# Will this change to a Trainium2 kernel pass its check?

The kernel runs 3 model parts in a row (persimmon, moonl, qwen317) on the 8 cores of one Trainium2 chip. It is written with Tile and Bass and kept as a source tree under src/, which a build step joins into one file. The check builds it, runs it in the instruction-level simulator with the race detector on, and compares the outputs with a reference. The source before the change passes.

## The change

~~~diff
--- a/src/common/exchange.py
+++ b/src/common/exchange.py
@@ -1,4 +1,6 @@
 from contextlib import contextmanager
+from concourse import mybir
+from concourse.replica_groups import get_cc_xor_peer_info
 CORES = 8
 ALL = [list(range(CORES))]
 class Exchange:
@@ -20,4 +22,23 @@
         self.send(dst, src, repeat="R p k i -> S p R k i")
     def stack_rows(self, dst, src):
         self.send(dst, src, repeat="R p n -> S (R p) n")
+    def to_first(self, pages):
+        sem = self.call.sems[self.used]
+        self.used += 1
+        for arm in self.job.tc.SwitchCoreId([mybir.EngineType.Pool], n=128):
+            rank = arm.logical % CORES
+            first = arm.logical - rank
+            if rank:
+                peer = get_cc_xor_peer_info(arm.logical, rank)
+                to = dict(pid=peer.peer_pid, routing_id=peer.peer_routing_id, dma_engine_mask=peer.peer_dma_mask)
+                for page, rows in pages:
+                    self.call.remote_dma(page[16 * rank : 16 * rank + 16, :], rows, remote_sem=sem, **to)
+            else:
+                masks = [get_cc_xor_peer_info(first + r, r).peer_dma_mask for r in range(1, CORES)]
+                count = len(pages) * sum(m.bit_count() for m in masks)
+                self.call.wait_inc(sem, count, acquire=[page[:] for page, _ in pages])
+    def store(self, out, pages, tiles):
+        for t, (page, rows) in zip(tiles, pages):
+            self.job.sp.dma_start(out[128 * t : 128 * t + 16, :], rows)
+            self.job.sp.dma_start(out[128 * t + 16 : 128 * t + 128, :], page[16:, :])
 
--- a/src/moonl/tail.py
+++ b/src/moonl/tail.py
@@ -8,8 +8,7 @@
     job.touch(res)
     marks, read = fold(job, received, n, WIDTH, banks, res[:], out[:n, :])
     job.result([out, *(getattr(m, f"recv{t}") for t in HALVES[half])], [*marks, read])
-def store(job, t):
-    leaf, at = getattr(job.mem, f"leaf{t}"), 16 * (t % 3)
-    job.exchange.stack_rows(leaf[:], getattr(job.mem, f"yrows{t // 3}")[at : at + 16, :])
-    job.sp.dma_start(job.outs[1][128 * t : 128 * t + 128, :], leaf[:])
+def pages(job, tiles):
+    m = job.mem
+    return [(getattr(m, f"leaf{t}"), getattr(m, f"yrows{t // 3}")[16 * (t % 3) : 16 * (t % 3) + 16, :]) for t in tiles]
 
--- a/src/persimmon/tail.py
+++ b/src/persimmon/tail.py
@@ -1,6 +1,6 @@
 from src.common.fold import fold
 from src.common.order import hold
-from src.persimmon.config import HALVES, WIDTH
+from src.persimmon.config import HALVES, TILES, WIDTH
 ROWS = 48
 def rows_out(job, half, banks):
     m = job.mem
@@ -12,8 +12,7 @@
     marks, read = fold(job, received, ROWS, WIDTH, banks, res, rows, bias)
     job.result([rows, *received], [*marks, read])
     return marks
-def store(job, t):
-    page, rows = getattr(job.mem, f"page{t}"), getattr(job.mem, f"rows{t // 3}")
-    job.exchange.stack_rows(page[:], rows[16 * (t % 3) : 16 * (t % 3) + 16, :])
-    job.sp.dma_start(job.outs[0][128 * t : 128 * t + 128, :], page[:])
+def pages(job):
+    m = job.mem
+    return [(getattr(m, f"page{t}"), getattr(m, f"rows{t // 3}")[16 * (t % 3) : 16 * (t % 3) + 16, :]) for t in range(TILES)]
 
--- a/src/schedule.py
+++ b/src/schedule.py
@@ -67,7 +67,6 @@
                 with job.section():
                     advance(steps, 1)
                     normed = p_middle.norm_rows(job, 0, own[0], m.ring(0, 1, 7))
-                    advance(steps, 2)
                     p_middle.flip_half(job, 0, normed, (m.banks[0], m.banks[1]))
                 x.gather(m.gathered0[:], m.flipped0[:])
             with job.section():
@@ -179,8 +178,9 @@
         with job.section():
             own, _ = m_enter.flip(job, 1, m.middle_normed, normed, "moonl_g_m", (m.banks[4], m.banks[5]))
         x.gather(m.tokens1[:], own[:])
-        for t in range(6):
-            p_tail.store(job, t)
+        x.to_first(p_tail.pages(job))
+        with job.tc.If(job.rank < 1):
+            x.store(job.outs[0], p_tail.pages(job), range(6))
         job.act.preload_act_table_set("silu_and_others")
         for half in range(2):
             with job.section():
@@ -211,14 +211,12 @@
         m_tail.rows_out(job, 1, m.ring(6, 7))
     x.stack_rows(narrow(received[5]), m.yrows1[16:32, :])
     down(1, 2)
-    for t in (3, 4):
-        m_tail.store(job, t)
+    x.to_first(m_tail.pages(job, (3, 4)))
     with job.section():
         normed = q_enter.pick(job, m.recv5, q_banks)
     with job.section():
         m_tail.rows_out(job, 0, m.ring(6, 7))
-    for t in range(3):
-        m_tail.store(job, t)
+    x.to_first(m_tail.pages(job, range(3)))
     with job.section():
         keep(job, m.banks[5], 4)
         q_enter.flip(job, normed, flip_bank)
@@ -234,14 +232,16 @@
     p_plan.place(job.mem)
     m_plan.place(job.mem)
     q_plan.place(job.mem)
-    m = job.mem
+    m, x = job.mem, job.exchange
     gathers = [m.gathered0, m.gathered1, m.tokens0, m.tokens1, m.latent0, m.latent1]
     pages = numbered(m, "page", range(6)) + numbered(m, "leaf", range(5))
     with job.tc.manual_schedule():
         opening = persimmon_opening(job)
-        with job.exchange.block([t[:] for t in numbered(m, "recv", range(6)) + gathers + pages], sends=43):
+        with x.block([t[:] for t in numbered(m, "recv", range(6)) + gathers + pages], sends=35):
             persimmon_attention_up(job, opening)
             gate_up = moonl_attention(job, *persimmon_down_moonl_entry(job))
             moonl_down_qwen317(job, gate_up)
-        job.sp.dma_start(job.outs[2][:, :], m.y3[:])
+            with job.tc.If(job.rank < 1):
+                x.store(job.outs[1], m_tail.pages(job, range(5)), range(5))
+                job.sp.dma_start(job.outs[2][:, :], m.y3[:])
 
~~~

## Review

The change replaces stack_rows stores by to_first with a shared semaphore and a store on rank 0. src/schedule.py from its start: in which order do the sections and sends run before the change?

~~~text
$ cat -n src/schedule.py | sed -n '1,80p'
1	from src.common.attend import advance, finish
2	from src.common.warm import keep
3	from src.moonl import attention as m_attention
4	from src.moonl import config as m_config
5	from src.moonl import enter as m_enter
6	from src.moonl import middle as m_middle
7	from src.moonl import mlp as m_mlp
8	from src.moonl import plan as m_plan
9	from src.moonl import project as m_project
10	from src.moonl import tail as m_tail
11	from src.persimmon import attention as p_attention
12	from src.persimmon import middle as p_middle
13	from src.persimmon import mlp as p_mlp
14	from src.persimmon import opening as p_opening
15	from src.persimmon import plan as p_plan
16	from src.persimmon import tail as p_tail
17	from src.qwen317 import attend as q_attend
18	from src.qwen317 import enter as q_enter
19	from src.qwen317 import finish as q_finish
20	from src.qwen317 import plan as q_plan
21	from src.qwen317 import prepare as q_prepare
22	from src.qwen317 import project as q_project
23	def numbered(m, name, numbers):
24	    return [getattr(m, f"{name}{i}") for i in numbers]
25	def sender(job):
26	    return lambda tile: getattr(job.mem, f"send{tile % 3}")
27	def persimmon_opening(job):
28	    m, x = job.mem, job.exchange
29	    with x.block([m.first0[:], m.first1[:]], sends=2):
30	        with job.section():
31	            opening = p_opening.Opening(job)
32	            opening.norm(0)
33	        x.gather(m.first0[:], m.flipped0[:])
34	        with job.section():
35	            opening.norm(1)
36	        x.gather(m.first1[:], m.flipped1[:])
37	    with job.section():
38	        opening.spread(p_plan.VECTORS + m_plan.VECTORS + q_plan.VECTORS)
39	        opening.arrange(0)
40	        opening.projections(range(2))
41	    return opening
42	def persimmon_projections(job, opening):
43	    with job.section():
44	        opening.projections(range(2, 5))
45	        steps = p_attention.begin(job).tiles(range(6), sender(job))
46	        advance(steps, 2)
47	        opening.all(5)
48	        m_plan.load_projections(job, [opening.full[5]])
49	        opening.finish(4)
50	        opening.flip(3, 5)
51	        opening.begin(5)
52	        advance(steps, 2)
53	        opening.flip(4, 7)
54	        advance(steps, 1)
55	        opening.finish(5)
56	        advance(steps, 1)
57	        opening.flip(5, 7)
58	        opening.close(7)
59	    return steps
60	def persimmon_attention_up(job, opening):
61	    m, x = job.mem, job.exchange
62	    received = numbered(m, "recv", range(6))
63	    own, steps = opening.own, persimmon_projections(job, opening)
64	    if True:
65	        for t in range(6):
66	            if t == 4:
67	                with job.section():
68	                    advance(steps, 1)
69	                    normed = p_middle.norm_rows(job, 0, own[0], m.ring(0, 1, 7))
70	                    advance(steps, 2)
71	                    p_middle.flip_half(job, 0, normed, (m.banks[0], m.banks[1]))
72	                x.gather(m.gathered0[:], m.flipped0[:])
73	            with job.section():
74	                _, rows, copies = finish(steps)
75	                job.result([rows], copies)
76	            x.scatter(received[t][:], rows[:])
77	        assert next(steps, None) is None
78	        up = p_mlp.Up(job)
79	        with job.section():
80	            up.blocks(0, range(0, 1))
~~~

Lines 65 to 77 show the order before the change: at t equal to 4 one advance of 1, norm_rows, an advance of 2, flip_half, then finish. The earlier lines covered src/schedule.py only to line 80 and did not show the old store loop. The file from line 160 to line 239: where do the stores of both models stand, and what comes after the last send inside the block?

~~~text
$ cat -n src/schedule.py | sed -n '160,239p'
160	        for t in range(5):
161	            with job.section():
162	                _, rows, copies = finish(steps)
163	                job.result([rows], copies)
164	            x.scatter(narrow(received[t]), narrow(rows))
165	            if t == 3:
166	                with job.section():
167	                    normed = m_middle.norm_rows(job, 0, m.ring(0, 1))
168	        assert next(steps, None) is None
169	        with job.section():
170	            q_prepare.clear(job, [attention.read])
171	            job.key_marks = [None] * 8
172	            q_prepare.flip_keys(job, range(8), m.ring(2, 3))
173	            own, _ = m_enter.flip(job, 0, m.middle_normed, normed, "moonl_g_m", (m.banks[4], m.banks[5]))
174	        x.gather(m.tokens0[:], own[:])
175	        with job.section():
176	            normed = m_middle.norm_rows(job, 1, m.ring(0, 1))
177	            q_prepare.flip_keys(job, range(8, 16), m.ring(2, 3))
178	        gate_up = m_mlp.GateUp(job)
179	        with job.section():
180	            own, _ = m_enter.flip(job, 1, m.middle_normed, normed, "moonl_g_m", (m.banks[4], m.banks[5]))
181	        x.gather(m.tokens1[:], own[:])
182	        for t in range(6):
183	            p_tail.store(job, t)
184	        job.act.preload_act_table_set("silu_and_others")
185	        for half in range(2):
186	            with job.section():
187	                full = gate_up.blocks(half, range(m_config.HIDDEN_BLOCKS))
188	                job.result([getattr(m, f"tokens{half}")], [full])
189	                if half:
190	                    q_plan.load_values(job, [full])
191	                    q_prepare.tables(job)
192	                    job.act.preload_act_table_set("natural_log_exp_and_others")
193	                else:
194	                    q_plan.load_weights(job, [projected])
195	                    q_plan.load_small(job, [projected])
196	    return gate_up
197	def moonl_down_qwen317(job, gate_up):
198	    m, x = job.mem, job.exchange
199	    received = numbered(m, "recv", range(6))
200	    narrow = lambda t: t[:, : m_config.WIDTH]
201	    banks, q_banks, flip_bank = m.ring(0, 1, 2, 3), m.ring(0, 1, 2, 3), m.banks[4]
202	    def down(*tiles):
203	        for t in tiles:
204	            rows = sender(job)(t)
205	            with job.section():
206	                copies, _ = m_mlp.down(job, t, rows, banks, gate_up.ready)
207	                job.result([rows], copies)
208	            x.scatter(narrow(received[t]), narrow(rows))
209	    down(4, 3, 0)
210	    with job.section():
211	        m_tail.rows_out(job, 1, m.ring(6, 7))
212	    x.stack_rows(narrow(received[5]), m.yrows1[16:32, :])
213	    down(1, 2)
214	    for t in (3, 4):
215	        m_tail.store(job, t)
216	    with job.section():
217	        normed = q_enter.pick(job, m.recv5, q_banks)
218	    with job.section():
219	        m_tail.rows_out(job, 0, m.ring(6, 7))
220	    for t in range(3):
221	        m_tail.store(job, t)
222	    with job.section():
223	        keep(job, m.banks[5], 4)
224	        q_enter.flip(job, normed, flip_bank)
225	        q_project.project(job, m.banks[5])
226	        scored = q_attend.scores(job, m.banks[6], flip_bank)
227	        softened = q_attend.soften(job, m.banks[6], scored)
228	        mixed = q_attend.values(job, m.banks[7], flip_bank, softened)
229	        q_finish.product(job, mixed, q_banks, m.y3)
230	    x.stack_rows(m.recv4[:], m.y3[:])
231	    with job.section():
232	        q_finish.total(job, m.recv4, q_banks)
233	def run(job):
234	    p_plan.place(job.mem)
235	    m_plan.place(job.mem)
236	    q_plan.place(job.mem)
237	    m = job.mem
238	    gathers = [m.gathered0, m.gathered1, m.tokens0, m.tokens1, m.latent0, m.latent1]
239	    pages = numbered(m, "page", range(6)) + numbered(m, "leaf", range(5))
~~~

The schedule shows the order of sends, not how a send works. src/common/exchange.py whole: how are the semaphores taken, and which calls underlie a send?

~~~text
$ cat -n src/common/exchange.py | sed -n '1,40p'
1	from contextlib import contextmanager
2	CORES = 8
3	ALL = [list(range(CORES))]
4	class Exchange:
5	    def __init__(self, job):
6	        self.job, self.call, self.used = job, None, 0
7	    @contextmanager
8	    def block(self, buffers, sends):
9	        with self.job.tc.collective(replica_groups=ALL, sems=sends, shared_outs=buffers) as self.call:
10	            self.used = 0
11	            yield
12	    def send(self, dst, src, **pattern):
13	        sem = self.call.sems[self.used]
14	        self.used += 1
15	        count = self.call.remote_dma_broadcast_einops(dst, src, remote_sem=sem, **pattern)
16	        self.call.wait_inc(sem, count, acquire=[dst])
17	    def scatter(self, dst, src):
18	        self.send(dst, src, rearrange="R (S i) n -> S (R i) n")
19	    def gather(self, dst, src):
20	        self.send(dst, src, repeat="R p k i -> S p R k i")
21	    def stack_rows(self, dst, src):
22	        self.send(dst, src, repeat="R p n -> S (R p) n")
~~~

Lines 12 to 16 of src/common/exchange.py show one semaphore per send and a wait_inc on each core; schedule lines give no view of the library. Hazards opened: the to_first count, pages overlaid by other tiles, the If on rank, and banks after the dropped advance. Where are remote_dma, wait_inc, SwitchCoreId and get_cc_xor_peer_info defined?

~~~text
$ grep -rnE 'def (remote_dma|wait_inc|SwitchCoreId|collective|get_cc_xor_peer_info|remote_dma_broadcast_einops|If|manual_schedule)\b' lib/concourse
(library or docs, not printed)
~~~

No placement has been shown yet. src/moonl/plan.py from its start: where are the leaves and yrows placed, and which tiles share those bytes and in which phases?

~~~text
$ cat -n src/moonl/plan.py | sed -n '1,80p'
1	import concourse.bass as bass
2	import numpy as np
3	from src.common import attend
4	from src.common.arena import BF16, F32
5	EIGHT, FOUR = ("core_a", "core_b", "hbm"), ("core_a", "core_b")
6	SHARDS = {
7	    "moonl_w_q": (None, FOUR),
8	    "moonl_w_lift": (None, FOUR),
9	    "moonl_w_o": (FOUR, None),
10	    "moonl_w_gate": (None, EIGHT),
11	    "moonl_w_up": (None, EIGHT),
12	    "moonl_w_down": (EIGHT, None),
13	}
14	VECTORS = [f"moonl_{n}" for n in ("g_a", "g_c", "g_m")]
15	def place(mem):
16	    put = mem.place
17	    put("tokens0", (128, 8, 12, 48), BF16, 24576, (5, 9))
18	    put("tokens1", (128, 8, 12, 32), BF16, 33792, (5, 9))
19	    put("latent0", (128, 8, 4, 48), BF16, 39936, (5, 7))
20	    put("latent1", (128, 8, 4, 32), BF16, 43008, (5, 7))
21	    put("v2", (128, 5, 256), BF16, 45056, (7, 8))
22	    put("krT", (128, 5, 128), BF16, 47616, (7, 8))
23	    put("wq2", (128, 12, 384), BF16, 49152, (1, 7))
24	    put("wkv", (128, 12, 448), BF16, 58368, (1, 7))
25	    put("wlift", (128, 3, 512), BF16, 69120, (1, 7))
26	    put("wgu", (128, 12, 1024), BF16, 73728, (5, 9))
27	    put("wo2", (128, 2, 1536), BF16, 98304, (5, 8))
28	    put("wdn2", (128, 4, 1536), BF16, 139264, (7, 10))
29	    put("qnT", (128, 2, 5, 128), BF16, 151552, (7, 8))
30	    put("knT", (128, 2, 5, 128), BF16, 154112, (7, 8))
31	    put("hid2T", (128, 4, 5, 128), BF16, 151552, (9, 10))
32	    put("res20", (48, 1536), F32, 156672, (8, 11))
33	    put("res21", (32, 1536), F32, 164864, (8, 11))
34	    attend.place(mem, "m_", 173056, (8, 8))
35	    put("own0", (128, 12, 48), BF16, 193536, (5, 10))
36	    put("ownlat0", (128, 4, 48), BF16, 194688, (5, 10))
37	    put("own1", (128, 12, 32), BF16, 195072, (5, 10))
38	    put("ownlat1", (128, 4, 32), BF16, 195840, (5, 10))
39	    put("entry_normed", (48, 1536), BF16, 156672, (6, 7))
40	    put("middle_normed", (48, 1536), BF16, 130048, (8, 9))
41	    put("lat32", (48, 128), F32, 104448, (5, 7))
42	    put("latn", (48, 512), BF16, 104960, (5, 7))
43	    put("room3", (128, 8), F32, 210816, (5, 11))
44	    put("own_angles", (48, 2, 2, 32), BF16, 210848, (1, 7))
45	    put("angles2", (128, 2, 5, 32), BF16, 211104, (1, 7))
46	    put("odd_flag", (128, 1), F32, 211744, (0, 8))
47	    put("qrT", (128, 5, 128), BF16, 122880, (7, 8))
48	    put("wide_angles", (128, 2, 5, 128), BF16, 176896, (5, 7))
49	    put("latp", (128, 3, 5, 128), BF16, 173056, (7, 7))
50	    put("qt", (128, 384), F32, 135424, (7, 7))
51	    put("qx", (128, 384), F32, 136960, (7, 7))
52	    put("qraw", (128, 384), BF16, 138496, (7, 7))
53	    put("yrows0", (48, 1536), BF16, 103424, (10, 11))
54	    put("yrows1", (32, 1536), BF16, 177152, (10, 11))
55	    for t in range(5):
56	        put(f"leaf{t}", (128, 1536), BF16, 90112 + 3072 * (t - 3) if t > 2 else 139264 + 3072 * t, (10, 11) if t > 2 else (11, 11))
57	    for i in range(2):
58	        put(f"turn2_{i}", (128, 5, 128), F32, 124160 + 2560 * i, (7, 7))
59	        put(f"silu{i}", (128, 384), F32, 134144 + 1536 * i, (9, 9))
60	def load_projections(job, after):
61	    m, ins, load = job.mem, job.ins, job.stream.load
62	    job.touch(m.wq2, m.wkv, m.wlift, m.angles2, m.own_angles, m.odd_flag)
63	    odd = job.rank % 2
64	    by_block = lambda name: ins[f"moonl_{name}"].rearrange("(k p) c -> p k c", p=128)
65	    job.wkv_mark = load(m.wkv[:], by_block("w_kv"), after)
66	    job.wq2_marks = []
67	    for h in range(2):
68	        for first, width, at in ((0, 128, 128 * h), (128, 64, 256 + 64 * h)):
69	            src = by_block("w_q")[:, :, bass.ds(odd * 192 + (192 * h + first), width)]
70	            job.wq2_marks.append(load(m.wq2[:, :, at : at + width], src, after))
71	    job.wlift_mark = load(m.wlift[:], by_block("w_lift")[:, :, bass.ds(odd * 256, 512)], after)
72	    job.angle2_marks = []
73	    for j, n in enumerate(("cos", "sin")):
74	        src = ins[f"moonl_{n}"]
75	        job.angle2_marks.append(load(m.angles2[:, j], src.rearrange("(t p) c -> p t c", p=128)))
76	        for t in range(5):
77	            half, at = t // 3, 16 * (t % 3)
78	            own = src[bass.ds(job.rank * 16 + 128 * t, 16), :]
79	            job.angle2_marks.append(load(m.own_angles[at : at + 16, half, j, :], own))
80	    flags = job.nc.inline_tensor(np.repeat(np.array([[1.0], [0.0]], np.float32), 128, axis=1), name="odd_flags")
~~~

The preceding lines placed Moonl tiles only; the Persimmon placements that share bytes with page and leaf are unseen. src/persimmon/plan.py: which tiles use the bytes from 49152 to 73728?

~~~text
$ cat -n src/persimmon/plan.py | sed -n '1,80p'
1	import concourse.bass as bass
2	from src.common import attend
3	from src.common.arena import BF16, F32
4	EIGHT = ("core_a", "core_b", "hbm")
5	SHARDS = {
6	    **{f"persimmon_w_{n}": (None, EIGHT) for n in ("q", "k", "v", "up")},
7	    **{f"persimmon_b_{n}": (EIGHT,) for n in ("q", "k", "v", "up")},
8	    **{f"persimmon_w_{n}": (EIGHT, None) for n in ("o", "down")},
9	}
10	VECTORS = [f"persimmon_{n}" for n in ("g_m", "b_m", "b_up")]
11	def place(mem):
12	    put = mem.place
13	    put("first0", (128, 8, 16, 48), BF16, 0, (0, 0))
14	    put("first1", (128, 8, 16, 48), BF16, 12288, (0, 0))
15	    put("gathered0", (128, 8, 16, 48), BF16, 24576, (1, 4))
16	    put("gathered1", (128, 8, 16, 48), BF16, 36864, (1, 4))
17	    put("hT", (128, 16, 768), BF16, 24576, (0, 0))
18	    for i in range(6):
19	        put(f"recv{i}", (128, 2048), BF16, 4096 * i, (1, 11))
20	    put("wqkv", (128, 3, 16, 256), BF16, 49152, (0, 0))
21	    put("wup", (128, 16, 1024), BF16, 73728, (0, 4))
22	    put("wdn", (128, 8, 2048), BF16, 106496, (0, 6))
23	    put("wo", (128, 2, 2048), BF16, 139264, (0, 2))
24	    put("qkT", (128, 4, 768), BF16, 147456, (1, 2))
25	    put("v", (128, 6, 256), BF16, 153600, (0, 2))
26	    put("hidT", (128, 8, 6, 128), BF16, 139264, (3, 6))
27	    for i in range(2):
28	        put(f"qk{i}", (128, 8, 64), F32, 156672 + 2048 * i, (0, 0))
29	        put(f"turned{i}", (128, 8, 64), F32, 160768 + 2048 * i, (0, 0))
30	        put(f"squares{i}", (128, 8, 64), F32, 164864 + 2048 * i, (0, 0))
31	        put(f"crossed{i}", (128, 8, 32), F32, 168960 + 1024 * i, (0, 0))
32	        put(f"qkr{i}", (128, 512), BF16, 171008 + 1024 * i, (0, 0))
33	        put(f"qk_sums{i}", (128, 16), F32, 192256 + 64 * i, (0, 0))
34	    put("turn_a", (128, 6, 2, 64), F32, 186112, (0, 0))
35	    put("turn_b", (128, 6, 2, 32), F32, 189184, (0, 0))
36	    put("angles", (128, 2, 6, 16), BF16, 177792, (0, 0))
37	    put("head_gain", (128, 2, 64), F32, 183744, (0, 0))
38	    put("small_rows", (1, 896), BF16, 184256, (0, 0))
39	    put("norm_cols16", (128, 2, 16), BF16, 179968, (0, 0))
40	    put("norm_cols", (128, 2, 16), F32, 180032, (0, 0))
41	    put("qkv_bias", (128, 768), BF16, 190720, (0, 0))
42	    put("normed0", (48, 2048), BF16, 147456, (0, 0))
43	    put("normed1", (48, 2048), BF16, 173056, (0, 0))
44	    put("table32", (128, 560), F32, 181248, (0, 0))
45	    put("vec_rows", (128, 128), BF16, 183488, (0, 0))
46	    put("res0", (48, 2048), F32, 156672, (1, 5))
47	    put("res1", (48, 2048), F32, 164864, (1, 7))
48	    for i in range(2):
49	        put(f"relu{i}", (128, 384), F32, 151552 + 1536 * i, (3, 4))
50	    attend.place(mem, "p_", 173056, (1, 2))
51	    for i in range(3):
52	        put(f"send{i}", (128, 2048), BF16, 181248 + 4096 * i, (1, 11))
53	    put("flipped0", (128, 16, 48), BF16, 193536, (0, 4))
54	    put("flipped1", (128, 16, 48), BF16, 195072, (0, 4))
55	    put("rows0", (48, 2048), BF16, 196608, (0, 11))
56	    put("rows1", (48, 2048), BF16, 200704, (0, 11))
57	    for t in range(6):
58	        put(f"page{t}", (128, 2048), BF16, 49152 + 4096 * t, (9, 9))
59	    put("table16", (128, 560), BF16, 204800, (0, 11))
60	    put("vec_cols", (128, 128), F32, 205920, (0, 11))
61	    put("bias_rows", (33, 2048), BF16, 206432, (0, 7))
62	    put("ones", (33, 128), BF16, 211776, (0, 7))
63	    put("room", (128, 32), F32, 210528, (0, 11))
64	    put("room2", (128, 32), F32, 210656, (0, 11))
65	    put("eps", (128, 2), F32, 210784, (0, 11))
66	def load_inputs(job):
67	    m, ins, load = job.mem, job.ins, job.stream.load
68	    job.touch(m.wqkv, m.norm_cols16)
69	    cols = ((j, ins[f"persimmon_{n}"].rearrange("(p k) -> p k", k=16)) for j, n in enumerate(("g_a", "b_a")))
70	    job.norm_cols_marks = [load(m.norm_cols16[:, j, :], src) for j, src in cols]
71	    job.wqkv_marks = [[], []]
72	    for part in range(2):
73	        for j, n in enumerate("qkv"):
74	            w = ins[f"persimmon_w_{n}"].rearrange("(p k) c -> p k c", k=16)
75	            ks = slice(8 * part, 8 * part + 8)
76	            job.wqkv_marks[part].append(load(m.wqkv[:, j, ks, :], w[:, ks, :]))
77	def load_rows(job, batch):
78	    m, ins, at = job.mem, job.ins, 0
79	    job.touch(m.small_rows, m.angles)
80	    for n in ("b_q", "b_k", "b_v", "g_qn", "g_kn"):
~~~

The Persimmon lines do not cover qwen317 tiles. src/qwen317/plan.py: does any qwen317 tile overlap leaf0 to leaf4 or yrows0 and yrows1 while the postponed stores still read them?

~~~text
$ cat -n src/qwen317/plan.py | sed -n '1,70p'
1	import numpy as np
2	from src.common.arena import BF16, F32
3	EIGHT = ("core_a", "core_b", "hbm")
4	SHARDS = {
5	    **{f"qwen317_w_{n}": (None, EIGHT) for n in "qkv"},
6	    **{f"qwen317_{n}_past": (None, EIGHT, None, None) for n in "kv"},
7	    "qwen317_w_o": (EIGHT, None),
8	}
9	VECTORS = ["qwen317_g_a"]
10	def place(mem):
11	    put = mem.place
12	    put("kcache", (128, 16, 512), BF16, 106496, (7, 11))
13	    put("wqkv3", (128, 16, 512), BF16, 57344, (10, 11))
14	    put("wo3", (128, 2, 2048), BF16, 49152, (10, 11))
15	    put("vcache", (128, 16, 4, 128), BF16, 73728, (10, 11))
16	    put("spread_q", (128, 16, 32), BF16, 98304, (9, 11))
17	    put("spread_p", (128, 4, 16, 32), BF16, 99328, (9, 11))
18	    put("gain3", (32, 2, 128), BF16, 206432, (8, 11))
19	    put("angles3", (32, 2, 64), BF16, 206944, (8, 11))
20	    put("turn3", (32, 2, 2, 128), F32, 207200, (8, 11))
21	    put("pick", (32, 2), F32, 209248, (8, 11))
22	    put("x3", (16, 2048), BF16, 173056, (11, 11))
23	    put("h3", (16, 2048), BF16, 122880, (11, 11))
24	    put("y3", (16, 2048), BF16, 126976, (11, 11))
25	    put("h3T", (128, 16, 32), BF16, 131072, (11, 11))
26	    put("qk3", (32, 2, 128), F32, 132096, (11, 11))
27	    put("v3", (32, 128), F32, 133120, (11, 11))
28	    put("turned3", (32, 2, 128), F32, 133632, (11, 11))
29	    put("crossed3", (32, 2, 128), F32, 134656, (11, 11))
30	    put("junk3", (32, 128), F32, 135680, (11, 11))
31	    put("qkr3", (32, 2, 128), BF16, 136192, (11, 11))
32	    put("stats3", (32, 16), F32, 136704, (11, 11))
33	    put("p3", (32, 512), BF16, 136768, (11, 11))
34	    put("mix3", (32, 128), F32, 137792, (11, 11))
35	    put("mixr3", (32, 128), BF16, 138304, (11, 11))
36	    put("mixT3", (128, 32), BF16, 138560, (11, 11))
37	def load_keys(job, parts, after):
38	    m = job.mem
39	    job.touch(m.kcache)
40	    src = job.ins["qwen317_k_past"].rearrange("b o (p j) e -> p (b o) (j e)", j=4)
41	    for i in parts:
42	        job.kcache_marks[i] = job.stream.load(m.kcache[:, 4 * i : 4 * i + 4, :], src[:, 4 * i : 4 * i + 4], after)
43	def load_values(job, after):
44	    m = job.mem
45	    job.touch(m.vcache)
46	    src = job.ins["qwen317_v_past"].rearrange("b o (p j) e -> p (b o) j e", j=4)
47	    job.vcache_marks = [job.stream.load(m.vcache[:, 4 * i : 4 * i + 4], src[:, 4 * i : 4 * i + 4], after) for i in range(4)]
48	def load_weights(job, after):
49	    m, load = job.mem, job.stream.load
50	    job.touch(m.wqkv3, m.wo3)
51	    job.wqkv3_marks = []
52	    for n, at, width in (("q", 0, 256), ("k", 256, 128), ("v", 384, 128)):
53	        w = job.ins[f"qwen317_w_{n}"].rearrange("(k p) c -> p k c", p=128)
54	        job.wqkv3_marks.append(load(m.wqkv3[:, :, at : at + width], w, after))
55	    wo = job.ins["qwen317_w_o"].rearrange("(k p) c -> p k c", p=128)
56	    job.wo3_mark = load(m.wo3[:], wo, after)
57	def load_small(job, after):
58	    m, ins, load = job.mem, job.ins, job.stream.load
59	    job.touch(m.gain3, m.angles3, m.pick)
60	    job.small3_marks = []
61	    for j, n in enumerate(("g_qn", "g_kn")):
62	        g = ins[f"qwen317_{n}"].rearrange("(o c) -> o c", o=1).broadcast_to([32, 128])
63	        job.small3_marks.append(load(m.gain3[:, j, :], g, after))
64	    for j, n in enumerate(("cos", "sin")):
65	        job.small3_marks.append(load(m.angles3[:, j, :], ins[f"qwen317_{n}"].broadcast_to([32, 64]), after))
66	    pick = job.nc.inline_tensor((np.arange(32)[:, None] % 2 == np.arange(2)[None, :]).astype(np.float32), name="pick")
67	    job.small3_marks.append(load(m.pick[:], pick[:, :], after))
~~~

Open next is the dropped advance: which steps and banks does src/common/attend.py tie to one advance?

~~~text
$ cat -n src/common/attend.py | sed -n '1,80p'
1	from concourse import mybir
2	from src.common.arena import BF16, F32
3	from src.common.order import Ring, Slot, hold
4	from src.common.warm import keep
5	Op, Act = mybir.AluOpType, mybir.ActivationFunctionType
6	AX = mybir.AxisListType
7	def place(mem, prefix, at, phases):
8	    for i in range(2):
9	        mem.place(f"{prefix}probs{i}", (128, 768), BF16, at + 1536 * i, phases)
10	        mem.place(f"{prefix}probsT{i}", (128, 768), BF16, at + 3072 + 1536 * i, phases)
11	        mem.place(f"{prefix}mixT{i}", (128, 256), BF16, at + 6144 + 512 * i, phases)
12	    mem.place(f"{prefix}soft_room", (128, 8), F32, at + 7168, phases)
13	def advance(steps, n):
14	    for _ in range(n):
15	        assert next(steps) is None
16	def finish(steps):
17	    while (done := next(steps)) is None:
18	        pass
19	    return done
20	class Unit:
21	    def __init__(self, tile, head):
22	        self.tile, self.head, self.keys = tile, head, 128 * (tile + 1)
23	class Attention:
24	    def __init__(self, job, view):
25	        m = job.mem
26	        self.job, self.view = job, view
27	        self.score_banks = Ring([m.banks[0:2], m.banks[2:4]])
28	        self.flip_banks, self.mix_bank = m.ring(4, 5), m.banks[6]
29	        self.out_banks, self.late_banks = m.ring(7), m.ring(7, 0, 1, 2, 3)
30	        pair = lambda name: Ring([Slot(getattr(m, f"{view.prefix}{name}{i}")) for i in range(2)])
31	        self.probs, self.flips, self.mixes = pair("probs"), pair("probsT"), pair("mixT")
32	        self.room = getattr(m, f"{view.prefix}soft_room")
33	        self.rooms = Ring([self.room[:, 2 * i : 2 * i + 2] for i in range(4)])
34	        self.chunks, self.copies = [], []
35	    def tiles(self, tiles, send):
36	        units = [Unit(t, h) for t in tiles for h in range(self.view.heads)]
37	        n = len(units)
38	        for i in range(-2, n + 1):
39	            keep(self.job, self.out_banks.items[0], self.view.fillers.get(i, 0))
40	            if i + 2 < n:
41	                self.scores(units[i + 2])
42	            if 0 <= i + 1 < n:
43	                self.soften(units[i + 1])
44	            if 0 <= i < n:
45	                self.flip(units[i])
46	            if i >= 1:
47	                self.mix(units[i - 1])
48	            done = [self.output(self.out_banks) for _ in range(min(self.view.chunks_a_step, len(self.chunks)))]
49	            if i >= 1 and units[i - 1].head == self.view.heads - 1:
50	                self.collect(units[i - 1], send(units[i - 1].tile))
51	            yield done[-1] if done else None
52	        while self.chunks:
53	            yield self.output(self.late_banks)
54	    def scores(self, u):
55	        job, pe = self.job, self.job.pe
56	        u.banks = self.score_banks.next()
57	        u.pair = u.banks[0].pair
58	        job.touch(u.pair, job.mem.table16, *self.view.operands[0])
59	        hold(pe, u.banks[0].free, u.banks[1].free, *self.view.score_marks(u.tile))
60	        for start in range(0, u.keys, 512):
61	            stop = min(start + 512, u.keys)
62	            terms = self.view.score_terms(u.head, u.tile, slice(start, stop))
63	            for j, (q, k) in enumerate(terms):
64	                ends = stop < u.keys and j == len(terms) - 1
65	                pe.matmul(u.pair[:, start:stop], q, k, start=j == 0, stop=ends)
66	        u.scored = job.P.tick(pe.matmul(u.pair[:, u.keys - 128 : u.keys], job.ident, job.causal, start=False, stop=True))
67	    def soften(self, u):
68	        job = self.job
69	        u.probs, room = self.probs.next(), self.rooms.next()
70	        top, u.total = room[:, 0:1], room[:, 1:2]
71	        job.touch(u.pair, self.room, u.probs.t)
72	        u.p, s = u.probs.t[:, : u.keys], u.pair[:, : u.keys]
73	        hold(job.dve, u.scored)
74	        maxed = job.V.tick(job.dve.tensor_reduce(top, s, AX.X, Op.max, negate=True))
75	        hold(job.act, maxed, u.probs.free)
76	        u.exped = job.A.tick(job.act.activation(u.p, s, Act.Exp, bias=top, accum_out=u.total))
77	        u.banks[0].free = u.banks[1].free = u.exped
78	    def flip(self, u):
79	        job, dve, pe = self.job, self.job.dve, self.job.pe
80	        hold(dve, u.exped)
~~~

Lines 27, 38 to 56 and 77 show that one step scores unit i+2 in the pair of banks 0-1 or 2-3 and that soften, one step later, renews the free mark of that pair (line 77); flip_half on banks 0 and 1 could thus meet live scores. With 4 heads unit 22 of 24 in banks 0-1 is softened in the kept advance. src/persimmon/middle.py: which marks and banks do norm_rows and flip_half pass on?

~~~text
$ cat -n src/persimmon/middle.py | sed -n '1,45p'
1	from concourse import mybir
2	from src.common.flip import flip_rows
3	from src.common.fold import fold
4	from src.common.norms import layer_stats
5	from src.common.order import hold
6	from src.common.tables import column
7	from src.persimmon.config import BLOCKS, EPS, WIDTH
8	Op = mybir.AluOpType
9	ROWS = 48
10	def norm_rows(job, half, own, banks):
11	    m, dve = job.mem, job.dve
12	    rows, res = getattr(m, f"rows{half}"), getattr(m, f"res{half}")
13	    received = [getattr(m, f"recv{3 * half + j}") for j in range(3)]
14	    job.touch(res, rows, m.room2, m.ones, m.bias_rows)
15	    hold(job.pe, job.bias_row_marks[0], job.ones_ready)
16	    hold(dve, *own)
17	    bias = m.ones[0:1, :], m.bias_rows[0:1, :]
18	    marks, read = fold(job, received, ROWS, WIDTH, banks, rows, res, bias)
19	    hold(dve, *marks)
20	    parts = [res[:, 512 * i : 512 * i + 512] for i in range(4)]
21	    mean, scale, ready = layer_stats(job, parts, EPS, m.room2[:ROWS, :])
22	    hold(dve, ready)
23	    job.result(received, [read])
24	    return job.V.tick(dve.tensor_scalar(rows[:], res[:], mean, scale, Op.subtract, Op.mult))
25	def flip_half(job, half, normed, banks):
26	    m = job.mem
27	    rows, out = getattr(m, f"rows{half}"), getattr(m, f"flipped{half}")
28	    job.touch(rows, m.vec_cols)
29	    block = lambda k: rows[:, 128 * k : 128 * k + 128]
30	    gain, bias = (lambda k: column(job, "persimmon_g_m", k)), (lambda k: column(job, "persimmon_b_m", k))
31	    marks, _ = flip_rows(job, block, ROWS, BLOCKS, banks, out, gain, bias, (normed,))
32	    job.result([out], marks)
~~~

Line 31 passes the mark of norm_rows to flip_rows, and the steps of the dropped advance pass nothing to it. Whether the banks are held is decided in flip_rows, imported from src/common/flip.py at line 2. Does flip_rows hold the free mark of banks 0 and 1 and the mark normed?

~~~text
$ cat -n src/common/flip.py | sed -n '1,45p'
1	from concourse import mybir
2	from src.common.order import hold
3	Op, Act = mybir.AluOpType, mybir.ActivationFunctionType
4	def flip_rows(job, block, rows, blocks, banks, out, gain, bias=None, wait=()):
5	    pe, half, marks = job.pe, (blocks + 1) // 2, []
6	    job.touch(job.mem.table16)
7	    hold(pe, *wait)
8	    for which, bank in enumerate(banks):
9	        ks = range(half) if which == 0 else range(half, blocks)
10	        job.touch(bank.pair)
11	        hold(pe, bank.free)
12	        for at, k in enumerate(ks):
13	            last = pe.transpose(bank.b16[:, rows * at : rows * at + rows], block(k), job.ident[:rows, :rows])
14	        full = job.P.tick(last)
15	        hold(job.dve if which else job.act, full)
16	        for at, k in enumerate(ks):
17	            piece = bank.b16[:, rows * at : rows * at + rows]
18	            if which == 0:
19	                last = job.act.activation(out[:, k, :], piece, Act.Identity, bias=bias(k) if bias else 0.0, scale=gain(k))
20	            elif bias:
21	                last = job.dve.tensor_scalar(out[:, k, :], piece, gain(k), bias(k), Op.mult, Op.add)
22	            else:
23	                last = job.dve.tensor_scalar(out[:, k, :], piece, gain(k), None, Op.mult)
24	        bank.free = (job.V if which else job.A).tick(last)
25	        marks.append(bank.free)
26	    return marks, full
~~~

Lines 7 and 11 of src/common/flip.py hold Pe on normed and on each bank's free mark, which line 24 renews, so flip_rows keeps its banks without the dropped advance. The changed stores write the three outputs on rank 0 alone. Which lines under src/ name the outputs and the value of HEADS?

~~~text
$ grep -rnE 'outs|OUT|Output|out_specs|output|shard|num_cores|replic|CoreId|mesh|HEADS =|HEADS,|TILES =' src
src/main.py:6:def input_shard_spec():
src/main.py:8:def tile_stack_persimmon_moonl_qwen317_kernel(tc, ins, outs):
src/main.py:9:    schedule.run(Job(tc, ins, outs))
src/moonl/config.py:2:HEADS, PLAIN, TURNED, VALUE = 2, 128, 64, 128
src/moonl/tail.py:14:    job.sp.dma_start(job.outs[1][128 * t : 128 * t + 128, :], leaf[:])
src/moonl/project.py:4:from src.moonl.config import BLOCKS, HALVES, HEADS, LATENT_BLOCKS, PLAIN, SCALE, TILES
src/moonl/attention.py:4:from src.moonl.config import HEADS, TURNED, VALUE
src/moonl/attention.py:6:    prefix, heads, chunks, chunks_a_step = "m_", HEADS, 3, 2
src/schedule.py:246:        job.sp.dma_start(job.outs[2][:, :], m.y3[:])
src/common/tables.py:6:OUT_OF_SIGHT = -1e30
src/common/tables.py:13:    table[:, P : 2 * P] = np.where(np.arange(P)[:, None] >= np.arange(P)[None, :], 0.0, OUT_OF_SIGHT)
src/common/exchange.py:9:        with self.job.tc.collective(replica_groups=ALL, sems=sends, shared_outs=buffers) as self.call:
src/common/job.py:7:    def __init__(self, tc, ins, outs):
src/common/job.py:8:        self.tc, self.nc, self.ins, self.outs = tc, tc.nc, ins, outs
src/common/attend.py:48:            done = [self.output(self.out_banks) for _ in range(min(self.view.chunks_a_step, len(self.chunks)))]
src/common/attend.py:53:            yield self.output(self.late_banks)
src/common/attend.py:111:    def output(self, banks):
src/persimmon/config.py:2:HEADS, HEAD, TURN = 4, 64, 16
src/persimmon/tail.py:18:    job.sp.dma_start(job.outs[0][128 * t : 128 * t + 128, :], page[:])
src/persimmon/attention.py:4:    prefix, heads, chunks, chunks_a_step = "p_", HEADS, 4, 1
src/build.py:1:"""Joins the modules under src/ into the graded kernel file: python src/build.py [output file].
~~~

Src/persimmon/config.py line 2 gives HEADS as 4, so unit 22 closes the bank hazard; those lines did not show how outputs are declared or whether each core's copy is compared. The earlier grep pointed to lib/concourse/replica_groups.py line 551: which peer and which engine mask does get_cc_xor_peer_info return?

~~~text
$ cat -n lib/concourse/replica_groups.py | sed -n '500,579p'
(library or docs, not printed)
~~~

Lines 551 to 565 compute the mask from the same pair core and xor that both ends name, so sender and receiver count the same mask. Still open: which cores' outputs are compared, and how the If's join orders its stores. Does the check pass with these open?

## Verdict

1. Change: to_first sends pages and leaves to rank 0 alone, two If blocks store there, and one advance of 2 goes.
2. Advance: Persimmon has 4 heads, hence 24 units. Tile 3 finishes at step 20 (attend.py 38-56); the kept advance softens unit 22 in banks 0-1, and unit 23 holds 2-3. flip.py 7 and 11 hold normed and bank.free. Closed.
3. Semaphores: 43 - 6 - 5 + 3 = 35. Both ends take the mask from the same core and xor (replica_groups.py 560-563), and each call of to_first takes its own semaphore, which all its pages share. Closed for the count.
4. Pages over wq2, wkv, wlift: a send follows tokens1, which needs attention rows of rank 0. Leaves 0-2 over wdn2 follow rows_out(0), leaves 3-4 over wgu follow rows_out(1), and both need rank 0's down tiles. Likely closed.
5. Late stores: leaf0-2 end at 139264 + 9216 = 148480; leaf3-4 take 90112 to 96256; vcache ends at 90112, yrows0 at 106496, yrows1 at 180224. The qwen317 plan does not cross them. Closed.
6. Open: wo3 and wqkv3 lie over pages, and the If's join was not read; outputs of ranks 1 to 7 stay unwritten. The latter weighs most; likely only rank 0 is compared.

Forecast: passes.

## The check

~~~text
tile_stack_persimmon_moonl_qwen317.py: 39 modules, 1824 lines
Relative error of output 0 in the simulator: 3.856e-03
Relative error of output 1 in the simulator: 5.331e-03
Relative error of output 2 in the simulator: 5.075e-03
1 passed
~~~

## What the pass rests on

The check passed with all three outputs near 4e-03 to 5e-03, which does not show why. The acquire list of wait_inc in to_first is the candidate, since the rank 0 stores read pages filled by peers. Where in lib/ is remote_wait_inc documented, with the instructions that wait for an announced arrival?

~~~text
$ grep -rnE 'def remote_wait_inc|remote_wait_inc\(|remote_wait_inc`' lib/concourse/bass.py
(library or docs, not printed)
~~~

The match in lib/concourse/bass.py at lines 848 to 853 is a wrapper that forwards to a Rust part, so it lists no waiting instructions; tile.py lines 737 to 742 name accesses of the acquired buffers. Which lines of lib/concourse/tile.py say what becomes of a shared buffer that no wait_inc acquires?

~~~text
$ grep -rnE 'acquire|not announced|unannounced' lib/concourse/tile.py
(library or docs, not printed)
~~~

Those lines, with lib/concourse/tile.py line 629, say that wait_inc declares data ready through its acquire or acquire_for_writing list, and that the token alone does not imply it. Each list given to to_first starts with page0, leaf3 or leaf0. Does the store of page0, first on sp, fail once the first buffer of each list is not acquired?

On rank 0, wait_inc in to_first announces the arrivals of seven peers, and its acquire list makes the sp stores that read the pages wait for them. All buffers of one list share one count, so leaving out a later one could be hidden by the wait of an earlier store on sp; the first is left out instead. The store of page0[16:] then likely starts while its bytes still hold the weights placed from 49152, wq2 among them, and is refused as a read of bytes last written through another tensor.

~~~diff
--- a/src/common/exchange.py
+++ b/src/common/exchange.py
@@ -36,7 +36,7 @@
             else:
                 masks = [get_cc_xor_peer_info(first + r, r).peer_dma_mask for r in range(1, CORES)]
                 count = len(pages) * sum(m.bit_count() for m in masks)
-                self.call.wait_inc(sem, count, acquire=[page[:] for page, _ in pages])
+                self.call.wait_inc(sem, count, acquire=[page[:] for page, _ in pages[1:]])
     def store(self, out, pages, tiles):
         for t, (page, rows) in zip(tiles, pages):
             self.job.sp.dma_start(out[128 * t : 128 * t + 16, :], rows)
~~~

Bad read: the check should stop in the simulator on core 0 (worker 1) at the sp read of page0 rows 16 to 127, potentially conflicting with a tensor placed there before, likely wq2; RaceCondition is the less likely outcome.

~~~text
tile_stack_persimmon_moonl_qwen317.py: 39 modules, 1824 lines
E   concourse.bass_interp.WorkerFailure: Worker process crashed during simulation: 1 (exit code 1)
E   Worker 1 raised RuntimeError: Attempt to read data for sbuf tensor timed_kernel/page0_158 (id: 67) accessed memory that's potentially conflicting with
E     - timed_kernel/wq2_177 (debug: Some(OpDebugInfo(OpDebugInfoData { op_name: None, tensorizer_id: None, filename: Some("tile_stack_persimmon_moonl_qwen317.py"), lineno: Some(56), bass_funcname: Some("common_arena__Arena.place"), kernel_name: Some("test_tile_stack_persimmon_moonl_qwen317:timed_kernel"), 
E    [len(self.mem_ids) = 157]
E   caused by RuntimeError: in instruction I-5326: OpDebugInfo(OpDebugInfoData { op_name: None, tensorizer_id: None, filename: Some("tile_stack_persimmon_moonl_qwen317.py"), lineno: Some(105), bass_funcname: Some("common_exchange__Exchange.store"), kernel_name: Some("test_tile_stack_persimmon_moonl_qwen317:timed_kernel"), 
1 failed
~~~

## Why

In to_first (src/common/exchange.py), rank 0's arm calls wait_inc on the list's semaphore with every page in acquire, and the store of page0 on the sp queue then reads rows that peers sent. With the first buffer of each list left out (page0, leaf3, leaf0), the check stopped in Exchange.store on worker 1, core 0: the read of page0 was refused as potentially conflicting with wq2, which also starts at 49152. That run bears out the acquire of page0. It does not isolate leaf3 and leaf0, the count, the If, or the dropped advance.

In the source before the change and in the version that passed, each page that a store read after the sends stood in the acquire list of the wait_inc announcing them; with page0 left out, its read was refused.

Read before the verdict: src/schedule.py:1-80, src/schedule.py:160-239, src/common/exchange.py:1-40, src/moonl/plan.py:1-80, src/persimmon/plan.py:1-80, src/qwen317/plan.py:1-70, src/common/attend.py:1-80, src/persimmon/middle.py:1-45, src/common/flip.py:1-45, lib/concourse/replica_groups.py:500-579.
